# Will this change to a Trainium2 kernel pass its check?

The kernel runs 4 model parts in a row (lintf, samvit, mingru, tinystar) on the 8 cores of one Trainium2 chip. It is written with Tile and Bass and kept as a source tree under src/, which a build step joins into one file. The check builds it, runs it in the instruction-level simulator with the race detector on, and compares the outputs with a reference. The source before the change passes.

## The change

~~~diff
--- a/src/common/stream.py
+++ b/src/common/stream.py
@@ -10,7 +10,7 @@
     def __init__(self, program):
         self.nc = program.nc
         self.ring = [program.tc.alloc_semaphore(f"load{i}") for i in range(RING)]
-        self.order, self.issued = [], 0
+        self.order, self.issued, self.parked = [], 0, {}
         self.begin()
     def begin(self):
         self.count, self.live, self.done, self.flying = [0] * RING, {}, [], []
@@ -23,6 +23,11 @@
             self.issue(batch)
             if batch.name == name:
                 return
+    def park(self, batches):
+        self.parked |= {b.name: b for b in batches}
+    def unpark(self, *names):
+        for name in names:
+            self.issue(self.parked.pop(name))
     def hold(self, mark):
         if mark is not None:
             self.nc.sync.wait_ge(mark.sem, mark.count)
--- a/src/lintf/mix.py
+++ b/src/lintf/mix.py
@@ -50,6 +50,7 @@
 def stage(p, k, states):
     q = queries(p, k)
     residual(p)
+    p.stream.unpark("s.hank")
     spin(p, 4, 5)
     state = summed(p, states)
     mT = ratio(p, q, state)
--- a/src/lintf/mlp.py
+++ b/src/lintf/mlp.py
@@ -25,6 +25,7 @@
 def stage(p, x1):
     t, bank = p.t, p.bank[RESIDUAL]
     p.act.engine.preload_act_table(FN.Gelu_apprx_tanh)
+    p.stream.unpark("s.vec", "s.rows")
     spin(p, 4, 6)
     h2 = norm(p, x1)
     p.stream.through("s.wv", after=h2[0])
--- a/src/mingru/loads.py
+++ b/src/mingru/loads.py
@@ -3,15 +3,15 @@
 from src.mingru import config as C
 def batches(p):
     i, t = (lambda n: p.ins["mingru_" + n]), p.t
-    plain = lambda name, src: Batch("m." + name, pieces(t("m." + name), i(src).rearrange("(k p) n -> p k n", p=128), 0, i(src).shape[0] // 128, 4))
-    split = lambda name, src: Batch("m." + name, pieces(t("m." + name), tiled(i(src)), 0, 4, 1))
+    plain = lambda name, src: [Batch(f"m.{name}{c}", pieces(t("m." + name), i(src).rearrange("(k p) n -> p k n", p=128), 4 * c, 4 * c + 4, 4)) for c in range(i(src).shape[0] // 512)]
+    split = lambda name, src: [Batch(f"m.{name}{c}", pieces(t("m." + name), tiled(i(src)), 2 * c, 2 * c + 2, 1)) for c in range(2)]
     w = lambda name, src: Batch("m." + name, [(t("m." + name), tiled(i(src)))])
     row = lambda n: i(n).rearrange("(a n) -> a n", a=1)
     small = Batch("m.vec", tall_loads([i("b_u"), i("b_f")], t("m.vec")) + [
         (t("m.rows"), row("b_o")),
         (t("m.ga"), row("g_a").to_broadcast([C.OWN, C.WIDTH])),
         (t("m.gm"), row("g_m").to_broadcast([C.ROWS, C.WIDTH])),
-    ])
-    own = [small, w("wf", "w_f"), w("wu", "w_u"), w("wy", "w_y"), plain("wo", "w_o")]
-    return own, [split("gate", "w_mgate"), split("up", "w_mup"), plain("down", "w_mdown")]
+    ], "scalar")
+    own = [w("wf", "w_f"), w("wu", "w_u"), w("wy", "w_y"), *plain("wo", "w_o")]
+    return [small], own, split("gate", "w_mgate"), split("up", "w_mup"), plain("down", "w_mdown")
 
--- a/src/mingru/mlp.py
+++ b/src/mingru/mlp.py
@@ -22,25 +22,25 @@
 def stage(p, trail):
     t, rows = p.t, C.ROWS
     steps = [(r, t("m.gT")[:, r, :]) for r in range(8)]
-    x1 = onto(p, turned_product(p, p.bank[2], t("m.wo"), steps, rows, 4, [trail.there, p.stream.mark("m.wo")]), 2)
+    x1 = onto(p, turned_product(p, p.bank[2], t("m.wo"), steps, rows, 4, [trail.there, p.stream.mark("m.wo0", "m.wo1")]), 2)
     spin(p, 1, 6)
     root = t("root")[:, 0:1]
     m = mean_square(p, residual(p), t("m.xn2"), t("root")[:, 1:2], root, C.EPS, x1)
     xn = p.dve.after(m).scalar_tensor_tensor(t("m.xn2"), residual(p), root[:rows, :], t("m.gm"), ALU.mult, ALU.mult)
     (m,) = turn(p, t("m.xn2"), (0,), (FOUR,), xn)
     h2 = p.dve.after(m).tensor_copy(t("m.h2T"), bf16(p.bank[0])[:, 0 : 4 * rows].rearrange("p (k r) -> p k r", k=4))
-    p.stream.through("t.wv", after=h2)
+    p.stream.through("t.down", after=h2)
     hid = []
     for c, (gb, ub) in enumerate(RING):
         for b, w in ((gb, t("m.gate")), (ub, t("m.up"))):
             for n in range(4):
                 j = 4 * c + n
-                m = chain(p, p.bank[b].ap[:, n * rows : n * rows + rows], [(w[:, k, j * 128 : j * 128 + 128], t("m.h2T")[:, k, :]) for k in range(4)], [h2, p.stream.mark("m.gate", "m.up"), p.bank[b].free])
+                m = chain(p, p.bank[b].ap[:, n * rows : n * rows + rows], [(w[:, k, j * 128 : j * 128 + 128], t("m.h2T")[:, k, :]) for k in range(4)], [h2, p.stream.mark("m.gate0", "m.gate1", "m.up0", "m.up1"), p.bank[b].free])
             if b == gb:
                 view = lambda bank: bank.ap[:, 0 : 4 * rows].rearrange("p (n r) -> p n r", n=4)
                 g = p.act.after(m).activation(t("m.sg")[:, 4 * c : 4 * c + 4, :], view(p.bank[gb]), FN.Silu)
         hid.append(p.dve.after(m, g).tensor_tensor(t("m.hid")[:, 4 * c : 4 * c + 4, :], view(p.bank[ub]), t("m.sg")[:, 4 * c : 4 * c + 4, :], ALU.mult))
-    steps = [(t("m.hid")[:, j, :], t("m.down")[:, j, :], hid[j // 4], p.stream.mark("m.down")) for j in range(12)]
+    steps = [(t("m.hid")[:, j, :], t("m.down")[:, j, :], hid[j // 4], p.stream.mark(f"m.down{j // 4}")) for j in range(12)]
     m = chain(p, residual(p), steps, xn, part="next")
     return p.dve.after(m).tensor_copy(t("m.y2"), residual(p))
 
--- a/src/mingru/scan.py
+++ b/src/mingru/scan.py
@@ -18,6 +18,7 @@
     b = p.pool.after(a).tensor_scalar(feed, th, -0.5, 0.5, ALU.mult, ALU.add)
     d = p.dve.after(mu, b).scalar_tensor_tensor(feed, u, cols[:, 0:1], feed, ALU.add, ALU.mult)
     s = p.act.after(my).activation(side, y, FN.Silu)
+    p.bank[4].free, p.bank[5].free, p.bank[6].free = a, d, s
     d = p.dve.after(k, d).tensor_tensor_scan(trail, keep, feed, 0.0, ALU.mult, ALU.add)
     split = lambda x, first, n: x[:, first : first + 8 * n].rearrange("p (m s j) -> p s m j", s=8, j=4)
     for dst, first, n in ((slice(0, C.CRIT), 8 * C.REST, C.CRIT), (slice(C.CRIT, C.ROWS), 0, C.REST)):
--- a/src/samvit/loads.py
+++ b/src/samvit/loads.py
@@ -9,10 +9,12 @@
     halves = i("w_o").rearrange("(a k p) n -> a p k n", a=2, p=128)
     pick = lambda a: halves[bass.ds(a, 1), :, :, :].rearrange("a p k n -> (a p) k n")
     up, down = tiled(i("w_up")), tiled(i("w_down"))
+    small = [
+        Batch("s.hank", [(t("s.hank"), bass.AP(i("pos_bias").tensor, 384, [[1, 128], [1023, 6], [1, 128]]))], "scalar"),
+        Batch("s.vec", wide_loads([i(n) for n in C.WIDE], t("s.wide")) + tall_loads([i(n) for n in C.TALL], t("s.tall")) + wide_loads([i("b_up")], t("s.bias")), "scalar"),
+        Batch("s.rows", wide_loads([i(n) for n in C.ROWS], t("s.rows")), "scalar"),
+    ]
     first = [
-        Batch("s.vec", wide_loads([i(n) for n in C.WIDE], t("s.wide")) + tall_loads([i(n) for n in C.TALL], t("s.tall")) + wide_loads([i("b_up")], t("s.bias"))),
-        Batch("s.rows", wide_loads([i(n) for n in C.ROWS], t("s.rows"))),
-        Batch("s.hank", [(t("s.hank"), bass.AP(i("pos_bias").tensor, 384, [[1, 128], [1023, 6], [1, 128]]))]),
         w("wq", "w_q"),
         w("wk", "w_k"),
         w("wv", "w_v"),
@@ -20,7 +22,7 @@
         Batch("s.far", [(t("s.far"), pick(1 - half))]),
         *[Batch(f"s.up{c}", pieces(t("s.up"), up, 2 * c, 2 * c + 2, 1)) for c in range(3)],
     ]
-    return first, [
+    return small, first, [
         *[Batch(f"s.down{c}", pieces(t("s.down"), down, 6 * c, 6 * c + 6, 2)) for c in range(2)],
     ]
 
--- a/src/samvit/mlp.py
+++ b/src/samvit/mlp.py
@@ -41,10 +41,10 @@
 def stage(p, heads):
     t = p.t
     p.act.engine.preload_act_table(FN.Gelu_apprx_tanh)
+    p.stream.unpark("m.vec", "t.vec")
     x1 = projected(p, heads)
     spin(p, 4, 6)
     h2, xh = norm(p, x1)
-    p.stream.through("t.vec", after=h2[0])
     hid = up_gelu(p, t("s.hid"), t("s.h2T"), t("s.up"), t("s.cols"), C.BIAS_UP, (0, 1, 6, 7), h2, [p.stream.mark("s.up0", "s.up1", "s.up2")] * 3)
     for c, out in enumerate(halves(p, PARTIAL)):
         steps = [bias_row(p, t("s.half"), C.ROW_DOWN, C.COLS[c], 128)]
--- a/src/schedule.py
+++ b/src/schedule.py
@@ -27,12 +27,12 @@
 from src.tinystar import total as t_total
 PLAN = [*consts.PLAN, *slots.PLAN, *l_plan.PLAN, *s_plan.PLAN, *m_plan.PLAN, *t_plan.PLAN]
 def fill(p, core):
-    first, second = s_loads.batches(p, core)
-    m_own, m_late = m_loads.batches(p)
-    vec, kn, vn, t_first, t_late = t_loads.batches(p, core)
-    small, gates, wo = m_own[:1], m_own[1:4], m_own[4:]
-    gate, up, down = m_late
-    for batches in (first, second, gates, [kn], small, [vec], [gate, up], wo, [down], t_first, [vn], t_late):
+    s_small, first, second = s_loads.batches(p, core)
+    m_small, own, gate, up, down = m_loads.batches(p)
+    t_small, keys, values, t_first, t_late = t_loads.batches(p, core)
+    for small in (s_small, m_small, t_small):
+        p.stream.park(small)
+    for batches in (first, second, own[:3], keys, own[3:], gate, up, down, t_first, values, t_late):
         p.stream.add(batches)
 def ahead(p):
     ready = m_scan.ahead(p)
@@ -54,7 +54,7 @@
             nc.gpsimd.remote_dma_hostgen_rebase()
             k, mine = l_attend.stage(p)
             states = exchange.gather(p, "states", t("l.states"), t("l.mine").rearrange("p j f -> p (j f)"), mine)
-            p.stream.through("s.rows", after=states.here)
+            p.stream.through("l.down1", after=states.here)
             y = l_mlp.stage(p, l_mix.stage(p, k, states))
             s_attend.ahead(p)
             s_attend.prepare(p)
@@ -65,31 +65,32 @@
             folds = m_windows.prepare(p)
             mT = s_scores.stage(p, qk, v)
             heads = exchange.swap(p, "heads", t("s.other"), t("s.mT").rearrange("p j r -> p (j r)"), mT)
-            p.stream.through("s.down1", after=heads.here)
+            p.stream.through("m.gate1", after=heads.here)
             s_mlp.early(p, mT)
             part = s_mlp.stage(p, heads)
             exchange.to_first(p, "y0", [(slots.by_rank(p.gathered["y0"]), t("l.pair")[:, 1, :])], None)
             halves = exchange.scatter(p, "halves", t("s.halves"), t("s.part"), part, "R (m S j) c -> S (R m j) c", m=4, j=4)
-            p.stream.through("m.gate", after=halves.here)
+            p.stream.through("m.up0", after=halves.here)
+            doubled = t_keys.double(p)
+            t_keys.turn(p, range(0, 5), (6, 7, 4, 5), doubled)
             p.act.engine.preload_act_table(FN.Silu)
             piece, y1 = m_windows.stage(p, folds, halves.there)
             pieces = exchange.gather(p, "pieces", t("m.pieces"), t("m.piece").rearrange("p k r -> p (k r)"), piece)
-            p.stream.through("m.wo", after=pieces.here)
+            p.stream.through("m.down0", after=pieces.here)
             ready = ahead(p)
-            t_keys.turn(p, range(0, 12), (4, 5, 6, 7), t_keys.double(p))
+            t_keys.turn(p, range(5, 8), (4, 5, 6, 7), doubled)
             warm.spin(p, 1, 4)
             g = m_scan.stage(p, pieces, ready)
             trail = exchange.scatter(p, "trail", t("m.gT"), t("m.g"), g)
-            p.stream.through("m.down", after=trail.here)
+            p.stream.through("t.vn", after=trail.here)
             m_mlp.early(p)
-            warm.spin(p, 1, 10)
+            t_keys.turn(p, range(8, 12), (3, 4, 5, 6), doubled)
+            warm.spin(p, 1, 3)
             y2 = m_mlp.stage(p, trail)
             t_query.prepare(p)
-            p.stream.through("t.vn")
             q, k, v = t_query.stage(p, y2)
             exchange.to_first(p, "y1y2", [(slots.by_fours(p.gathered["y1"]), t("m.y1")), (slots.by_fours(p.gathered["y2"]), t("m.y2"))], [y1, y2])
             mT = t_attend.stage(p, q, k, v)
-            p.stream.hold(mT)
             h2 = t_mlp.project(p, mT)
             h2s = exchange.gather(p, "h2s", t("t.h2s"), t("t.h2T").rearrange("p k r -> p (k r)"), h2)
             warm.spin(p, 6, 10)
--- a/src/tinystar/loads.py
+++ b/src/tinystar/loads.py
@@ -25,18 +25,20 @@
     plain = lambda name, src: Batch("t." + name, [(t("t." + name), i(src).rearrange("(k p) n -> p k n", p=128))])
     row = lambda n: i(n).rearrange("(a n) -> a n", a=1)
     table = p.nc.inline_tensor(selection(), name="row_selection")
-    own = [
+    small = [
         Batch("t.vec", wide_loads([i(n) for n in C.WIDE], t("t.wide")) + tall_loads([i(n) for n in C.TALL], t("t.tall")) + wide_loads([i("b_up")], t("t.bias")) + [
             (t("t.rows")[0:1, :], row("b_o")),
             (t("t.rows")[1:2, :], row("b_down")),
             (t("t.rows")[2:3, 0:64], row("b_k")),
             (t("t.rows")[2:3, 64:128], row("b_k")),
             (t("t.rows")[3:4, 0:64], row("b_v")),
-            (t("t.pick"), table[bass.ds(core, 1), :, :].rearrange("a i n -> (a i) n")),
-        ]),
+        ], "scalar"),
+    ]
+    keys = [
+        Batch("t.pick", [(t("t.pick"), table[bass.ds(core, 1), :, :].rearrange("a i n -> (a i) n"))]),
         Batch("t.kn", cache(p, core, "k", t("t.kn"))),
-        Batch("t.vn", cache(p, core, "v", t("t.vn"))),
     ]
+    values = [Batch("t.vn", cache(p, core, "v", t("t.vn")))]
     first = [Batch("t.wq", split(t("t.wq"), "w_q")), Batch("t.wk", split(t("t.wk")[:, :, 0, :], "w_k")), Batch("t.wv", split(t("t.wv"), "w_v"))]
-    return *own, first, [plain("wo", "w_o"), Batch("t.up", [(t("t.up"), tiled(i("w_up")))]), Batch("t.down", [(t("t.down"), tiled(i("w_down")))])]
+    return small, keys, values, first, [plain("wo", "w_o"), Batch("t.up", [(t("t.up"), tiled(i("w_up")))]), Batch("t.down", [(t("t.down"), tiled(i("w_down")))])]
 
--- a/src/tinystar/query.py
+++ b/src/tinystar/query.py
@@ -11,7 +11,7 @@
     columns(p, t("t.cols"), parts, 3, p.stream.mark("t.vec"), p.act)
     pool.tensor_copy(t("t.swap")[:, 0:64], t("ident")[:, 64:128])
     pool.tensor_copy(t("t.swap")[:, 64:128], t("ident")[:, 0:64])
-    pool.after(p.stream.mark("t.vec")).tensor_copy(t("t.sel"), t("t.pick"))
+    pool.after(p.stream.mark("t.pick")).tensor_copy(t("t.sel"), t("t.pick"))
 def prepare(p):
     pool, t = p.pool, p.t
     p.act.engine.preload_act_table(FN.Exp)
@@ -36,7 +36,6 @@
     hT = affine(p, t("t.hT"), src, C.TILES_A, C.GAIN_A, C.BIAS_A, m)
     p.bank[0].free = hT
     p.doubled = p.dve.after(p.stream.mark("t.wk")).tensor_copy(t("t.wk")[:, :, 1, :], t("t.wk")[:, :, 0, :])
-    p.stream.through("t.down", after=hT)
     q, qb = None, p.bank[1]
     for j in range(6):
         q = chain(p, qb.ap[:, j * B : j * B + B], cols_by(t("t.hT"), t("t.wq"), slice(j * 128, j * 128 + 128)), [hT, p.stream.mark("t.wq")])
~~~

## Review

Nothing is printed yet but the change, which splits batches, parks some of them on a scalar queue, moves key turns and adds releases of three banks. How does src/common/stream.py issue a batch, count its semaphores, and pick the queue?

~~~text
$ cat -n src/common/stream.py | sed -n '1,80p'
1	from src.common.isa import F32
2	from src.common.lanes import Mark
3	RING = 32
4	IN_FLIGHT = 4_000_000
5	LARGE = 60_000
6	class Batch:
7	    def __init__(self, name, loads, queue="sync"):
8	        self.name, self.loads, self.queue = name, loads, queue
9	class Stream:
10	    def __init__(self, program):
11	        self.nc = program.nc
12	        self.ring = [program.tc.alloc_semaphore(f"load{i}") for i in range(RING)]
13	        self.order, self.issued = [], 0
14	        self.begin()
15	    def begin(self):
16	        self.count, self.live, self.done, self.flying = [0] * RING, {}, [], []
17	    def add(self, batches):
18	        self.order += batches
19	    def through(self, name, after=None):
20	        self.hold(after)
21	        while True:
22	            batch = self.order.pop(0)
23	            self.issue(batch)
24	            if batch.name == name:
25	                return
26	    def hold(self, mark):
27	        if mark is not None:
28	            self.nc.sync.wait_ge(mark.sem, mark.count)
29	    def issue(self, batch):
30	        large = size_of(batch.loads[0][0]) >= LARGE
31	        groups = [[load] for load in batch.loads] if large else [batch.loads]
32	        self.live[batch.name] = [self.load(group, getattr(self.nc, batch.queue)) for group in groups]
33	    def load(self, loads, engine):
34	        slot = self.issued % RING
35	        self.issued += 1
36	        if self.count[slot]:
37	            engine.wait_ge(self.ring[slot], self.count[slot])
38	        self.count[slot] += 16 * len(loads)
39	        mark = Mark(self.ring[slot], self.count[slot])
40	        if engine is self.nc.sync:
41	            self.make_room(sum(size_of(dst) for dst, _ in loads), mark)
42	        for dst, src in loads:
43	            engine.dma_start(out=dst, in_=src).then_inc(self.ring[slot], 16)
44	        self.done += [(mark, dst) for dst, _ in loads]
45	        return mark
46	    def make_room(self, size, mark):
47	        while self.flying and sum(n for n, _ in self.flying) + size > IN_FLIGHT:
48	            _, oldest = self.flying.pop(0)
49	            self.nc.sync.wait_ge(oldest.sem, oldest.count)
50	        self.flying.append((size, mark))
51	    def mark(self, *names):
52	        return [self.live.get(n) for n in names]
53	    def finish(self, done):
54	        for mark, ap in self.done:
55	            t = ap.tensor
56	            done.setdefault((mark.sem, mark.count), []).append(t[tuple(slice(None) for _ in t.shape)])
57	def size_of(ap):
58	    n = 4 if ap.dtype == F32 else 2
59	    for k in ap.shape:
60	        n *= k
61	    return n
~~~

Stream.load takes semaphore slot issued mod 32 and waits for its previous count on the issuing engine; mark (lines 51-52) returns None for a batch not yet issued, so a late issue silently drops a wait. What program order does src/schedule.py give to the stages, throughs and slot plans?

~~~text
$ cat -n src/schedule.py | sed -n '1,80p'
1	from contextlib import ExitStack
2	from src.common import consts, exchange, outputs, slots, warm
3	from src.common.isa import ALU, FN
4	from src.common.program import Program
5	from src.lintf import attend as l_attend
6	from src.lintf import loads as l_loads
7	from src.lintf import mix as l_mix
8	from src.lintf import mlp as l_mlp
9	from src.lintf import plan as l_plan
10	from src.mingru import config as m_config
11	from src.mingru import loads as m_loads
12	from src.mingru import mlp as m_mlp
13	from src.mingru import plan as m_plan
14	from src.mingru import scan as m_scan
15	from src.mingru import windows as m_windows
16	from src.samvit import attend as s_attend
17	from src.samvit import loads as s_loads
18	from src.samvit import mlp as s_mlp
19	from src.samvit import plan as s_plan
20	from src.samvit import scores as s_scores
21	from src.tinystar import attend as t_attend
22	from src.tinystar import keys as t_keys
23	from src.tinystar import loads as t_loads
24	from src.tinystar import mlp as t_mlp
25	from src.tinystar import plan as t_plan
26	from src.tinystar import query as t_query
27	from src.tinystar import total as t_total
28	PLAN = [*consts.PLAN, *slots.PLAN, *l_plan.PLAN, *s_plan.PLAN, *m_plan.PLAN, *t_plan.PLAN]
29	def fill(p, core):
30	    first, second = s_loads.batches(p, core)
31	    m_own, m_late = m_loads.batches(p)
32	    vec, kn, vn, t_first, t_late = t_loads.batches(p, core)
33	    small, gates, wo = m_own[:1], m_own[1:4], m_own[4:]
34	    gate, up, down = m_late
35	    for batches in (first, second, gates, [kn], small, [vec], [gate, up], wo, [down], t_first, [vn], t_late):
36	        p.stream.add(batches)
37	def ahead(p):
38	    ready = m_scan.ahead(p)
39	    t_query.ahead(p)
40	    p.dve.after(p.stream.mark("t.vec")).tensor_scalar(p.t("t.eighth"), p.t("t.rows")[0:2, :], 0.125, None, ALU.mult)
41	    return ready
42	def run(tc, ins, outs):
43	    with ExitStack() as stack, tc.manual_schedule():
44	        p = Program(tc, ins, outs, PLAN, stack)
45	        t, nc = p.t, p.nc
46	        p.stream.add(l_loads.batches(p))
47	        side = nc.vector.snap(nc.vector.partition_id() // 4)
48	        p.gathered = slots.gathered(p)
49	        with p.section("stack"):
50	            p.stream.through("l.rows2")
51	            core = nc.sync.partition_id()
52	            fill(p, core)
53	            consts.make(p)
54	            nc.gpsimd.remote_dma_hostgen_rebase()
55	            k, mine = l_attend.stage(p)
56	            states = exchange.gather(p, "states", t("l.states"), t("l.mine").rearrange("p j f -> p (j f)"), mine)
57	            p.stream.through("s.rows", after=states.here)
58	            y = l_mlp.stage(p, l_mix.stage(p, k, states))
59	            s_attend.ahead(p)
60	            s_attend.prepare(p)
61	            warm.spin(p, 0, 6)
62	            rows = exchange.swap(p, "rows", t("l.pair")[:, 0, :], t("l.pair")[:, 1, :], y)
63	            p.stream.through("s.far", after=rows.here)
64	            qk, v = s_attend.stage(p, side, [y, rows.there])
65	            folds = m_windows.prepare(p)
66	            mT = s_scores.stage(p, qk, v)
67	            heads = exchange.swap(p, "heads", t("s.other"), t("s.mT").rearrange("p j r -> p (j r)"), mT)
68	            p.stream.through("s.down1", after=heads.here)
69	            s_mlp.early(p, mT)
70	            part = s_mlp.stage(p, heads)
71	            exchange.to_first(p, "y0", [(slots.by_rank(p.gathered["y0"]), t("l.pair")[:, 1, :])], None)
72	            halves = exchange.scatter(p, "halves", t("s.halves"), t("s.part"), part, "R (m S j) c -> S (R m j) c", m=4, j=4)
73	            p.stream.through("m.gate", after=halves.here)
74	            p.act.engine.preload_act_table(FN.Silu)
75	            piece, y1 = m_windows.stage(p, folds, halves.there)
76	            pieces = exchange.gather(p, "pieces", t("m.pieces"), t("m.piece").rearrange("p k r -> p (k r)"), piece)
77	            p.stream.through("m.wo", after=pieces.here)
78	            ready = ahead(p)
79	            t_keys.turn(p, range(0, 12), (4, 5, 6, 7), t_keys.double(p))
80	            warm.spin(p, 1, 4)
~~~

The schedule gives the order: after the change m.wf to m.gate1 issue once heads.here is met, m.down1 to t.vn once trail.here is met. Placement is decided by plans that src/schedule.py joins in PLAN. Which addresses does src/mingru/plan.py give to the weights that now load earlier, after heads.here?

~~~text
$ cat -n src/mingru/plan.py | sed -n '1,80p'
1	from src.common.arena import pack
2	from src.common.isa import BF16, F32
3	FIRST, A, G, M, T = "l_attend", "m_scan", "m_gates", "m_mlp", "t_attend"
4	PLAN = [
5	    *pack("const", 1024, ("s_attend", M), [
6	        ("m.vec", (2, 128), BF16),
7	        ("m.cols", (128, 3), F32),
8	        ("m.rows", (1, 512), BF16),
9	        ("m.ga", (64, 512), BF16),
10	        ("m.gm", (40, 512), BF16),
11	        ("m.fold", (128, 64), BF16),
12	        ("m.order", (64, 40), BF16),
13	    ]),
14	    *pack("w3", 0, (FIRST, M), [
15	        ("m.wy", (128, 4, 128), BF16),
16	        ("m.wu", (128, 4, 128), BF16),
17	        ("m.wf", (128, 4, 128), BF16),
18	        ("m.wo", (128, 8, 512), BF16),
19	    ]),
20	    *pack("w1", 0, ("s_attend", M), [
21	        ("m.gate", (128, 4, 1536), BF16),
22	        ("m.up", (128, 4, 1536), BF16),
23	        ("m.down", (128, 12, 512), BF16),
24	    ]),
25	    *pack("act", 0, (A, T), [("m.y1", (64, 768), BF16)]),
26	    *pack("act", 2048, (A, M), [
27	        ("m.total", (64, 2), F32),
28	        ("m.junk", (64, 512), BF16),
29	        ("m.xn", (64, 512), BF16),
30	        ("m.piece", (128, 4, 48), BF16),
31	    ]),
32	    *pack("act", 5120, (A, M), [
33	        ("m.th", (128, 320), F32),
34	        ("m.keep", (128, 320), F32),
35	        ("m.feed", (128, 320), F32),
36	        ("m.trail", (128, 320), F32),
37	        ("m.side", (128, 320), F32),
38	        ("m.g", (128, 8, 40), BF16),
39	    ]),
40	    *pack("act", 12288, (A, T), [
41	        ("m.xn2", (40, 512), BF16),
42	        ("m.h2T", (128, 4, 40), BF16),
43	        ("m.sg", (128, 12, 40), F32),
44	        ("m.hid", (128, 12, 40), BF16),
45	        ("m.y2", (40, 512), BF16),
46	        ("m.yT", (128, 4, 40), BF16),
47	    ]),
48	]
~~~

Placement is decided by plans that src/schedule.py joins in PLAN. Which addresses does src/lintf/plan.py give, and which of its tiles could still be read when the parked loads land?

~~~text
$ cat -n src/lintf/plan.py | sed -n '1,80p'
1	from src.common.arena import pack
2	from src.common.isa import BF16, F32
3	A, M = "l_attend", "l_mlp"
4	PLAN = [
5	    *pack("const", 1024, (A, M), [
6	        ("l.wide_a", (2, 512), BF16),
7	        ("l.tall", (16, 128), BF16),
8	        ("l.cols", (128, 32), F32),
9	        ("l.rows", (5, 512), BF16),
10	    ]),
11	    *pack("recv", 16640, (A, M), [("l.wide_m", (2, 512), BF16)]),
12	    *pack("w1", 0, (A, M), [
13	        ("l.wk", (128, 4, 512), BF16),
14	        ("l.wv", (128, 4, 512), BF16),
15	        ("l.wq", (128, 4, 512), BF16),
16	        ("l.wo", (128, 4, 512), BF16),
17	        ("l.up", (128, 4, 2048), BF16),
18	        ("l.down", (128, 16, 512), BF16),
19	    ]),
20	    *pack("act", 0, (A, M), [
21	        ("l.x", (128, 512), BF16),
22	        ("l.xn", (128, 512), BF16),
23	        ("l.hT", (128, 4, 128), BF16),
24	        ("l.low", (128, 512), F32),
25	        ("l.exp", (128, 512), F32),
26	        ("l.k", (128, 512), BF16),
27	        ("l.v", (128, 8, 65), BF16),
28	        ("l.mine", (128, 4, 65), BF16),
29	        ("l.state", (128, 4, 65), BF16),
30	        ("l.qT", (128, 4, 128), BF16),
31	        ("l.den", (128, 2, 4, 1), F32),
32	        ("l.mix", (128, 8, 64), BF16),
33	        ("l.mT", (128, 4, 128), BF16),
34	        ("l.h2T", (128, 4, 128), BF16),
35	        ("l.hid", (128, 16, 128), BF16),
36	    ]),
37	]
~~~

The two plans share bytes in m.vec to m.gm against l.wide_a to l.rows (const 1024) and in w1. Hazards to test: these reuses, marks left as None, ring slots on two queues, banks 3 to 7 in the moved turns, the dropped hold. In src/tinystar/keys.py, which banks, engines and waits do double and turn use?

~~~text
$ cat -n src/tinystar/keys.py | sed -n '1,40p'
1	from src.common.turn import bf16
2	def turn(p, seqs, banks, ready=None):
3	    t = p.t
4	    for n, b in enumerate(seqs):
5	        bank = p.bank[banks[n % len(banks)]]
6	        dst = bf16(bank)[:, 0:384]
7	        for i in range(3):
8	            lane = p.pe.after(ready, p.stream.mark("t.kn"), bank.free)
9	            src = t("t.kn")[:, b, 2 * i : 2 * i + 2, :].rearrange("p j e -> p (j e)")
10	            m = (lane if i == 2 else lane.quiet).transpose(dst[:, i * 128 : i * 128 + 128], src, t("ident"))
11	        out = t("t.kT")[:, b, :, :].rearrange("p i n -> p (i n)")
12	        bank.free = p.dve.after(m).tensor_copy(out, dst) if n % 2 else p.act.after(m).copy(out, dst)
13	def double(p):
14	    t = p.t
15	    return p.dve.after(p.stream.mark("t.kn")).tensor_copy(t("t.kn")[64:128, :, 5, :], t("t.kn")[0:64, :, 5, :])
~~~

The scan change releases banks 4, 5 and 6 with a, d and s. Which engine reads each bank in src/mingru/scan.py, and do a, d and s come after those reads?

~~~text
$ cat -n src/mingru/scan.py | sed -n '1,60p'
1	from src.common.isa import ALU, FN
2	from src.common.mm import chain
3	from src.common.vectors import columns
4	from src.mingru import config as C
5	def ahead(p):
6	    t = p.t
7	    m = columns(p, t("m.cols")[:, 0:2], [(t("m.vec"), [slice(0, 128)])], 2, p.stream.mark("m.vec"), p.act)
8	    return p.pool.after(m).tensor_scalar(t("m.cols")[:, 2:3], t("m.cols")[:, 1:2], C.SHIFT, 0.5, ALU.add, ALU.mult)
9	def stage(p, pieces, columns_ready):
10	    t, cols = p.t, p.t("m.cols")
11	    f, u, y = (p.bank[b].ap[:, 0 : C.LENGTH] for b in (4, 5, 6))
12	    x = t("m.pieces").rearrange("p r (k m j) -> p k m r j", k=4, j=4)
13	    over = lambda w: [(w[:, k, :], x[:, k, 0:10, :, :]) for k in range(4)]
14	    mf, mu, my = chain(p, f, over(t("m.wf")), [pieces.there, p.stream.mark("m.wf", "m.wu", "m.wy"), [p.bank[b].free for b in (4, 5, 6)]]), chain(p, u, over(t("m.wu"))), chain(p, y, over(t("m.wy")))
15	    th, keep, feed, trail, side = (t("m." + n) for n in ("th", "keep", "feed", "trail", "side"))
16	    a = p.act.after(mf, columns_ready).activation(th, f, FN.Tanh, bias=cols[:, 2:3], scale=0.5)
17	    k = p.dve.after(a).tensor_scalar(keep, th, 0.5, 0.5, ALU.mult, ALU.add)
18	    b = p.pool.after(a).tensor_scalar(feed, th, -0.5, 0.5, ALU.mult, ALU.add)
19	    d = p.dve.after(mu, b).scalar_tensor_tensor(feed, u, cols[:, 0:1], feed, ALU.add, ALU.mult)
20	    s = p.act.after(my).activation(side, y, FN.Silu)
21	    d = p.dve.after(k, d).tensor_tensor_scan(trail, keep, feed, 0.0, ALU.mult, ALU.add)
22	    split = lambda x, first, n: x[:, first : first + 8 * n].rearrange("p (m s j) -> p s m j", s=8, j=4)
23	    for dst, first, n in ((slice(0, C.CRIT), 8 * C.REST, C.CRIT), (slice(C.CRIT, C.ROWS), 0, C.REST)):
24	        out = t("m.g")[:, :, dst].rearrange("p s (m j) -> p s m j", j=4)
25	        m = p.dve.after(d, s).tensor_tensor(out, split(trail, first, n), split(side, first, n), ALU.mult)
26	    return m
~~~

Bank 3 is new to the third turn, placed between m_mlp.early and m_mlp.stage. Which banks and waits do those two use in src/mingru/mlp.py?

~~~text
$ cat -n src/mingru/mlp.py | sed -n '1,50p'
1	from src.common.isa import ALU, FN
2	from src.common.mm import bias_row, chain
3	from src.common.norm import mean_square
4	from src.common.turn import bf16, turn
5	from src.common.thin import add_rows, turned_product
6	from src.common.vectors import FOUR
7	from src.common.warm import spin
8	from src.mingru import config as C
9	ALL = slice(0, 512)
10	RESIDUAL = 7
11	RING = ((1, 2), (3, 4), (5, 6))
12	def residual(p):
13	    return p.bank[RESIDUAL].ap[: C.ROWS, :]
14	def early(p):
15	    t = p.t
16	    chain(p, residual(p), [(t("m.order"), t("m.y1")[:, 0:512]), bias_row(p, t("m.rows"), 0, ALL, C.ROWS)], p.bank[RESIDUAL].free, part="first")
17	def onto(p, mark, bank):
18	    src, dst = p.bank[bank].ap[:, 0 : 4 * C.ROWS].rearrange("p (k r) -> p k r", k=4), p.t("m.yT")
19	    m = p.bank[bank].free = p.dve.after(mark).tensor_copy(dst, src)
20	    outs = [residual(p)[:, j * 128 : j * 128 + 128] for j in range(4)]
21	    return add_rows(p, outs, dst, m)
22	def stage(p, trail):
23	    t, rows = p.t, C.ROWS
24	    steps = [(r, t("m.gT")[:, r, :]) for r in range(8)]
25	    x1 = onto(p, turned_product(p, p.bank[2], t("m.wo"), steps, rows, 4, [trail.there, p.stream.mark("m.wo")]), 2)
26	    spin(p, 1, 6)
27	    root = t("root")[:, 0:1]
28	    m = mean_square(p, residual(p), t("m.xn2"), t("root")[:, 1:2], root, C.EPS, x1)
29	    xn = p.dve.after(m).scalar_tensor_tensor(t("m.xn2"), residual(p), root[:rows, :], t("m.gm"), ALU.mult, ALU.mult)
30	    (m,) = turn(p, t("m.xn2"), (0,), (FOUR,), xn)
31	    h2 = p.dve.after(m).tensor_copy(t("m.h2T"), bf16(p.bank[0])[:, 0 : 4 * rows].rearrange("p (k r) -> p k r", k=4))
32	    p.stream.through("t.wv", after=h2)
33	    hid = []
34	    for c, (gb, ub) in enumerate(RING):
35	        for b, w in ((gb, t("m.gate")), (ub, t("m.up"))):
36	            for n in range(4):
37	                j = 4 * c + n
38	                m = chain(p, p.bank[b].ap[:, n * rows : n * rows + rows], [(w[:, k, j * 128 : j * 128 + 128], t("m.h2T")[:, k, :]) for k in range(4)], [h2, p.stream.mark("m.gate", "m.up"), p.bank[b].free])
39	            if b == gb:
40	                view = lambda bank: bank.ap[:, 0 : 4 * rows].rearrange("p (n r) -> p n r", n=4)
41	                g = p.act.after(m).activation(t("m.sg")[:, 4 * c : 4 * c + 4, :], view(p.bank[gb]), FN.Silu)
42	        hid.append(p.dve.after(m, g).tensor_tensor(t("m.hid")[:, 4 * c : 4 * c + 4, :], view(p.bank[ub]), t("m.sg")[:, 4 * c : 4 * c + 4, :], ALU.mult))
43	    steps = [(t("m.hid")[:, j, :], t("m.down")[:, j, :], hid[j // 4], p.stream.mark("m.down")) for j in range(12)]
44	    m = chain(p, residual(p), steps, xn, part="next")
45	    return p.dve.after(m).tensor_copy(t("m.y2"), residual(p))
~~~

The first turn now stands after s_mlp.stage, the halves scatter and double, on banks 6, 7, 4, 5. Which banks does src/samvit/mlp.py leave in use there, and who frees them?

~~~text
$ cat -n src/samvit/mlp.py | sed -n '1,65p'
1	from src.common.gelu import up_gelu
2	from src.common.isa import ALU, FN
3	from src.common.mm import bias_row, chain
4	from src.common.norm import centred_halves, statistics
5	from src.common.turn import bf16, scaled, turn
6	from src.common.vectors import SIX
7	from src.common.warm import spin
8	from src.samvit import config as C
9	RESIDUAL, PARTIAL = 1, 2
10	def halves(p, pair):
11	    return [p.pairs[pair][:, 0, :], p.pairs[pair][:, 1, 0:256]]
12	def early(p, mT):
13	    t, x = p.t, p.t("s.x").rearrange("p a f -> p (a f)")
14	    for c, out in enumerate(halves(p, RESIDUAL)):
15	        cols = C.COLS[c]
16	        steps = [(t("ident"), x[:, C.CHUNKS[c]]), bias_row(p, t("s.rows"), C.ROW_O, cols, 128)]
17	        steps += [(t("s.mT")[:, k, :], t("s.own")[:, k, cols], mT) for k in range(3)]
18	        chain(p, out, steps, [p.bank[2].free, p.bank[3].free, p.stream.mark("s.own")], part="first")
19	def projected(p, heads):
20	    t = p.t
21	    other = t("s.other").rearrange("p (k r) -> p k r", k=3)
22	    for c, out in enumerate(halves(p, RESIDUAL)):
23	        x1 = chain(p, out, [(other[:, k, :], t("s.far")[:, k, C.COLS[c]]) for k in range(3)], [heads.there, p.stream.mark("s.far")], part="next")
24	    return x1
25	def norm(p, x1):
26	    t, cols = p.t, p.t("s.cols")
27	    row = p.pairs[RESIDUAL][:, :, :].rearrange("p a f -> p (a f)")[:, 0:768]
28	    root = statistics(p, row, C.COLS, t("stat"), t("mean"), t("root")[:, 0:1], C.EPS, x1)
29	    xn = centred_halves(p, t("s.xn"), p.pairs[RESIDUAL][:, :, :], t("mean"), t("root")[:, 0:1], t("root")[:, 1:2], root)
30	    turned = turn(p, t("s.xn"), (6, 0), (SIX[4:6], SIX[0:4]), xn)
31	    marks = []
32	    for lane, bank, m0, tiles in ((p.dve, 0, turned[1], range(0, 4)), (p.act, 6, turned[0], range(4, 6))):
33	        for n, k in enumerate(tiles):
34	            m = scaled(p, lane, t("s.h2T")[:, k, :], bf16(p.bank[bank])[:, n * 128 : n * 128 + 128],
35	                       C.column(cols, C.TILES_M, k, C.GAIN_M), C.column(cols, C.TILES_M, k, C.BIAS_M), m0)
36	        p.bank[bank].free = m
37	        marks.append(m)
38	    xh = p.act.after(xn).activation(t("s.xh"), row, FN.Copy, scale=0.5)
39	    p.bank[2 * RESIDUAL].free = p.bank[2 * RESIDUAL + 1].free = xh
40	    return marks, xh
41	def stage(p, heads):
42	    t = p.t
43	    p.act.engine.preload_act_table(FN.Gelu_apprx_tanh)
44	    x1 = projected(p, heads)
45	    spin(p, 4, 6)
46	    h2, xh = norm(p, x1)
47	    p.stream.through("t.vec", after=h2[0])
48	    hid = up_gelu(p, t("s.hid"), t("s.h2T"), t("s.up"), t("s.cols"), C.BIAS_UP, (0, 1, 6, 7), h2, [p.stream.mark("s.up0", "s.up1", "s.up2")] * 3)
49	    for c, out in enumerate(halves(p, PARTIAL)):
50	        steps = [bias_row(p, t("s.half"), C.ROW_DOWN, C.COLS[c], 128)]
51	        steps += [(t("s.hid")[:, j, :], t("s.down")[:, j, C.COLS[c]], hid[j], p.stream.mark(f"s.down{j // 6}")) for j in range(12)]
52	        m = chain(p, out, steps, p.bank[4 + c].free)
53	        m = p.bank[4 + c].free = p.dve.after(m, xh).tensor_tensor(t("s.part")[:, C.COLS[c]], out, t("s.xh")[:, C.COLS[c]], ALU.add)
54	    return m
~~~

Turn in keys.py waits for bank.free; scan.py a, d, s are the readers of banks 4, 5, 6; after up_gelu samvit/mlp.py sets free of 4 and 5 only, so 6 and 7 are still to be traced. Does src/common/gelu.py release these banks with the engine that reads them last?

~~~text
$ cat -n src/common/gelu.py | sed -n '1,50p'
1	from src.common.isa import FN
2	from src.common.vectors import hidden
3	PER_BANK = 4
4	def up_gelu(p, hid, xT, w, cols, bias, ring, ready, landed, per_bank=PER_BANK, plain=False):
5	    tiles, rows, deep = hid.shape[1], hid.shape[2], xT.shape[1]
6	    units = [slice(j * 128, j * 128 + 128) for j in range(tiles)] if plain else hidden(tiles)
7	    column = lambda j: bias + (j if plain else 2 * j)
8	    marks = []
9	    for g in range(0, tiles, per_bank):
10	        bank = p.bank[ring[(g // per_bank) % len(ring)]]
11	        mine = range(g, min(g + per_bank, tiles))
12	        for j in mine:
13	            for k in range(deep):
14	                lane = p.pe.after(ready, landed[g // per_bank], bank.free)
15	                last = j == mine[-1] and k == deep - 1
16	                m = (lane if last else lane.quiet).matmul(bank.ap[:, (j - g) * rows : (j - g + 1) * rows], w[:, k, units[j]], xT[:, k, :], start=k == 0, stop=k == deep - 1)
17	        for j in mine:
18	            marks.append(p.act.after(m).activation(hid[:, j, :], bank.ap[:, (j - g) * rows : (j - g + 1) * rows], FN.Gelu_apprx_tanh, bias=cols[:, column(j) : column(j) + 1]))
19	        bank.free = marks[-1]
20	    return marks
~~~

up_gelu sets bank.free to the last act mark at line 19, so the banks it uses close. Does src/common/vectors.py columns use a bank or the vec tiles beyond its mark, and when is the bank freed?

~~~text
$ cat -n src/common/vectors.py | sed -n '1,60p'
1	from src.common.isa import BF16
2	def every(step, k, start=0):
3	    return slice(start + k, start + 128 * step, step)
4	FOUR = [every(4, k) for k in range(4)]
5	SIX = [every(6, k) for k in range(6)]
6	JOINED = FOUR + [every(2, k, 512) for k in range(2)]
7	REPEATED = FOUR + [every(2, k) for k in range(2)]
8	def hidden(tiles):
9	    return [every(tiles, k) for k in range(tiles)]
10	def tiled(src, joined=False):
11	    if joined:
12	        return [src[0:512, :].rearrange("(p k) n -> p k n", k=4), src[512:768, :].rearrange("(p k) n -> p k n", k=2)]
13	    return src.rearrange("(p k) n -> p k n", p=128)
14	def pieces(tile, src, first, last, step):
15	    return [(tile[:, k : k + step, :], src[:, k : k + step, :]) for k in range(first, last, step)]
16	def wide_loads(vectors, stack):
17	    return [(stack[i : i + 1, : v.shape[0]], v.rearrange("(a n) -> a n", a=1)) for i, v in enumerate(vectors)]
18	def tall_loads(vectors, stack):
19	    loads, at = [], 0
20	    for v in vectors:
21	        n = v.shape[0] // 128
22	        loads.append((stack[at : at + n, :], v.rearrange("(a n) -> a n", n=128)))
23	        at += n
24	    assert at == stack.shape[0]
25	    return loads
26	def columns(p, cols, parts, bank, ready, lane):
27	    dst = p.bank[bank].ap.bitcast(BF16)
28	    at, todo = 0, [(stack, s) for stack, slices in parts for s in slices]
29	    for i, (stack, s) in enumerate(todo):
30	        rows = stack.shape[0]
31	        step = rows + rows % 2
32	        lane_ = p.pe.after(ready, p.ident_ready, p.bank[bank].free)
33	        m = (lane_ if i == len(todo) - 1 else lane_.quiet).transpose(dst[:, at : at + rows], stack[:, s], p.t("ident")[:rows, :rows])
34	        at += step
35	    src = dst[:, 0:at]
36	    out = lane.after(m).copy(cols[:, 0:at], src) if lane is p.act else lane.after(m).tensor_copy(cols[:, 0:at], src)
37	    p.bank[bank].free = out
38	    return out
~~~

columns frees its bank at line 37. The first waits for s.hank, s.vec and s.rows stand in src/samvit/attend.py. Which lines come before the marks, and does a tile in const or w2 get read without one?

~~~text
$ cat -n src/samvit/attend.py | sed -n '1,55p'
1	from concourse import bass
2	from src.common.isa import ALU, FN
3	from src.common.mm import bias_row, chain, cols_by, rows_by
4	from src.common.norm import centred, statistics
5	from src.common.turn import bf16, scaled, turn
6	from src.common.vectors import JOINED, REPEATED, SIX, columns, hidden
7	from src.common.warm import spin
8	from src.samvit import config as C
9	EVEN, ODD = 5, 6
10	Q_BANKS, K_BANKS = (2, 3, 7), (0, 1, 2)
11	def ahead(p):
12	    parts = [(p.t("s.wide"), JOINED), (p.t("s.wide"), SIX), (p.t("s.tall"), [slice(0, 128)]), (p.t("s.bias"), hidden(12))]
13	    columns(p, p.t("s.cols"), parts, 1, p.stream.mark("s.vec"), p.act)
14	def prepare(p):
15	    t = p.t
16	    p.act.engine.preload_act_table(FN.Exp)
17	    p.dve.after(p.stream.mark("s.rows")).tensor_scalar(t("s.half")[:2, :], t("s.rows")[:2, :], 0.5, None, ALU.mult)
18	    for par, b in enumerate((EVEN, ODD)):
19	        chain(p, p.bank[b].ap[:, 0:384], [(t("flip"), t("s.hank")[:, par::2, :])], [p.bank[b].free, p.stream.mark("s.hank")], part="first")
20	def norm(p, side, rows):
21	    t, cols = p.t, p.t("s.cols")
22	    x = t("l.pair")[:, bass.ds(side, 1), :]
23	    root = statistics(p, x, [(slice(None), c) for c in C.CHUNKS], t("stat"), t("mean"), t("root")[:, 0:1], C.EPS, rows)
24	    xn = centred(p, t("s.xn")[:, 0:512].rearrange("p (a f) -> p a f", a=1), x, t("mean"), t("root")[:, 0:1], root)
25	    p.dve.tensor_copy(t("s.x"), x)
26	    spin(p, 4, 3)
27	    turned = turn(p, t("s.xn")[:, 0:512], (1, 0), (REPEATED[4:6], REPEATED[0:4]), xn)[::-1]
28	    marks = []
29	    for lane, bank, tiles in ((p.dve, 0, range(0, 4)), (p.act, 1, range(4, 6))):
30	        for n, i in enumerate(tiles):
31	            m = scaled(p, lane, t("s.hT")[:, i, :], bf16(p.bank[bank])[:, n * 128 : n * 128 + 128],
32	                       C.column(cols, C.TILES_A, i, C.GAIN_A), C.column(cols, C.TILES_A, i, C.BIAS_A), turned[bank])
33	        p.bank[bank].free = m
34	        marks.append(m)
35	    return marks
36	def project(p, hT):
37	    t, cols = p.t, p.t("s.cols")
38	    vb = p.bank[4]
39	    for j in range(3):
40	        s = slice(j * 128, j * 128 + 128)
41	        qb, kb = p.bank[Q_BANKS[j]], p.bank[K_BANKS[j]]
42	        q = chain(p, qb.ap[:, 0:128], cols_by(t("s.hT"), t("s.wq"), s), [hT, p.stream.mark("s.wq"), qb.free])
43	        q = p.dve.after(q).tensor_scalar(t("s.qT")[:, j, :], qb.ap[:, 0:128], cols[:, C.BIAS_Q + j : C.BIAS_Q + j + 1], C.SCALE, ALU.add, ALU.mult)
44	        k = chain(p, kb.ap[:, 0:128], cols_by(t("s.hT"), t("s.wk"), s), [p.stream.mark("s.wk"), kb.free])
45	        k = p.act.after(k).activation(t("s.kT")[:, j, :], kb.ap[:, 0:128], FN.Identity, bias=cols[:, C.BIAS_K + j : C.BIAS_K + j + 1])
46	        qb.free, kb.free = q, k
47	    v = chain(p, vb.ap[:, 0:384], rows_by(t("s.hT"), t("s.wv"), slice(0, 384)) + [bias_row(p, t("s.rows"), C.ROW_V, slice(0, 384), 128)], [p.stream.mark("s.wv", "s.rows"), vb.free])
48	    v = p.dve.after(v).tensor_copy(t("s.v"), vb.ap[:, 0:384].rearrange("p (h f) -> p h f", h=6))
49	    vb.free = v
50	    p.stream.through("s.up2", after=hT[0])
51	    return [q, k], v
52	def stage(p, side, rows):
53	    return project(p, norm(p, side, rows))
~~~

samvit/attend.py reads marks after the unparks. up_gelu with 12 tiles reaches banks 0, 1, 6 alone: who last reads bank 7 in src/samvit/scores.py?

~~~text
$ cat -n src/samvit/scores.py | sed -n '1,70p'
1	from src.common.isa import ALU, FN, X
2	from src.common.turn import bf16
3	from src.common.warm import spin
4	from src.samvit.attend import EVEN, ODD
5	MIX = 7
6	def scores(p, par, qk):
7	    t, lo, bank = p.t, par * 64, p.bank[(EVEN, ODD)[par]]
8	    for j in range(3):
9	        lane = p.pe.after(qk)
10	        m = (lane if j == 2 else lane.quiet).matmul(bank.ap[:, j * 128 : j * 128 + 128], t("s.qT")[lo : lo + 64, j, :], t("s.kT")[lo : lo + 64, j, :], start=False, stop=True, skip_group_check=True)
11	    return m
12	def softmax(p, par, m):
13	    t, bank = p.t, p.bank[(EVEN, ODD)[par]]
14	    s = bank.ap[:, 0:384].rearrange("p (j r) -> p j r", j=3)
15	    top, total, pr = t("s.top")[:, par, :], t("s.sum")[:, par, :], t("s.pr")[:, par, :, :]
16	    m = p.dve.after(m).tensor_reduce(top, s, X, ALU.max, negate=True)
17	    for j in range(3):
18	        m = p.act.after(m).activation(pr[:, j, :], s[:, j, :], FN.Exp, bias=top[:, j : j + 1], accum_out=total[:, j : j + 1])
19	    bank.free = m
20	    return m
21	def normalise(p, par, m):
22	    t = p.t
23	    total, pr = t("s.sum")[:, par, :], t("s.pr")[:, par, :, :]
24	    m = p.dve.after(m).reciprocal(total, total)
25	    marks = [p.dve.after(m).tensor_scalar(pr[:, j, :], pr[:, j, :], total[:, j : j + 1], None, ALU.mult) for j in range(3)]
26	    return marks
27	def mixed(p, par, marks, v):
28	    t, bank = p.t, p.bank[par]
29	    dst = bf16(bank)[:, 0:384].rearrange("p (j r) -> p j r", j=3)
30	    for j in range(3):
31	        lane = p.pe.after(marks[j], bank.free)
32	        m = (lane if j == 2 else lane.quiet).transpose(dst[:, j, :], t("s.pr")[:, par, j, :], t("ident"))
33	    if par == 0:
34	        m = p.dve.after(m).tensor_copy(t("s.prT")[:, par, :, :], dst)
35	    else:
36	        m = p.act.after(m).copy(t("s.prT")[:, par, :, :], dst)
37	    bank.free = m
38	    return m
39	def stage(p, qk, v):
40	    t, out = p.t, p.bank[MIX].ap[:, 0:384].rearrange("p (j r) -> p j r", j=3)
41	    raw = [scores(p, par, qk) for par in range(2)]
42	    spin(p, 4, 6)
43	    raised = [softmax(p, par, raw[par]) for par in range(2)]
44	    turned = [mixed(p, 0, normalise(p, 0, raised[0]), v)]
45	    spin(p, 4, 3)
46	    turned.append(mixed(p, 1, normalise(p, 1, raised[1]), v))
47	    spin(p, 4, 3)
48	    for par in range(2):
49	        for j in range(3):
50	            lane = p.pe.after(turned[par], v, p.bank[MIX].free)
51	            last = par == 1 and j == 2
52	            m = (lane if last else lane.quiet).matmul(out[par * 64 : par * 64 + 64, j, :], t("s.v")[:, 2 * j + par, :], t("s.prT")[:, par, j, :], start=True, stop=True)
53	    return p.dve.after(m).tensor_copy(t("s.mT"), out)
~~~

scores.py frees no bank 7, yet line 53 is its last reader and s_mlp.early (samvit/mlp.py lines 17-18) waits that mT on PE before the first turn, so bank 7 closes. The dropped hold stays open: its effect at the section end was not read. Does the changed kernel pass?

## Verdict

1. The change parks small batches for the scalar queue, splits the mingru weights, loads the weights and caches at other points, splits the key turns and drops hold(mT).
2. Marks: stream.py line 52 gives None before issue. s.hank, s.vec and s.rows are issued in lintf, before samvit/attend.py lines 13-19; t.vec before query.py line 11; t.pick and t.kn before their readers by through m.gate1. The new mingru names match the batches.
3. Bytes: m.gate and m.up reuse lintf bytes of w1 after heads.here and halves.here. m.vec reuses const 1024 from act, whose earlier waits in scores.py follow lintf.
4. Ring: a reused slot is waited for on the issuing engine (stream.py lines 36-37), always for an earlier issue, so no cycle appears.
5. Banks: up_gelu frees 6, samvit/mlp.py line 53 frees 4 and 5, bank 7 is covered by the mT wait in early. In scan.py a, d, s are the readers of 4, 5, 6; columns frees 3; the ring in mingru/mlp.py waits for each free.
6. The bank reuse weighs most and is ordered. Open: the dropped hold, since the end of the section in the library was not read; likely harmless, as the loads are all issued by then.

Forecast: passes.

## The check

~~~text
tile_stack_lintf_samvit_mingru_tinystar.py: 46 modules, 1596 lines
Relative error of output 0 in the simulator: 2.730e-03
Relative error of output 1 in the simulator: 4.127e-03
Relative error of output 2 in the simulator: 5.169e-03
Relative error of output 3 in the simulator: 6.181e-03
1 passed
~~~

## What the pass rests on

The check passed with all four outputs within 6.2e-03. The safety of the moved third turn rests on the releases of banks 4, 5 and 6 in scan.py, since m_mlp.early waits for bank 7 alone. Without that line, does the detector report the transposes against the gate reads?

The line in src/mingru/scan.py gives banks 4, 5 and 6 the marks a, d and s of the act, dve and act readers of the gate sums. The third key turn (seqs 8 to 11, banks 3, 4, 5, 6) now stands on PE after the scan with m_mlp.early between, which waits for bank 7 alone. Without the line bank.free holds the marks of the second turn, met before the scan, so the PE transposes into banks 4, 5 and 6 are unordered with the Tanh, the scalar_tensor_tensor and the Silu that read them. This should be a data race on PSUM.

~~~diff
--- a/src/mingru/scan.py
+++ b/src/mingru/scan.py
@@ -18,7 +18,6 @@
     b = p.pool.after(a).tensor_scalar(feed, th, -0.5, 0.5, ALU.mult, ALU.add)
     d = p.dve.after(mu, b).scalar_tensor_tensor(feed, u, cols[:, 0:1], feed, ALU.add, ALU.mult)
     s = p.act.after(my).activation(side, y, FN.Silu)
-    p.bank[4].free, p.bank[5].free, p.bank[6].free = a, d, s
     d = p.dve.after(k, d).tensor_tensor_scan(trail, keep, feed, 0.0, ALU.mult, ALU.add)
     split = lambda x, first, n: x[:, first : first + 8 * n].rearrange("p (m s j) -> p s m j", s=8, j=4)
     for dst, first, n in ((slice(0, C.CRIT), 8 * C.REST, C.CRIT), (slice(C.CRIT, C.ROWS), 0, C.REST)):
~~~

The build succeeds and the run stops with a PsumBankConflict on PSUM bank 4, between a PE transpose of the third key turn and the Tanh read of the act in mingru/scan.py.

~~~text
tile_stack_lintf_samvit_mingru_tinystar.py: 46 modules, 1595 lines
E   concourse.bass_interp.WorkerRaceCondition: Worker process crashed during simulation: 1 (exit code 1), 2 (exit code 1), 3 (exit code 1), 4 (exit code 1), 5 (exit code 1), 6 (exit code 1), 7 (exit code 1), 8 (exit code 1)
E   Worker 1 raised bass_rust.PsumBankConflict: PSUM bank conflict (core 0): PE WRITE(pair2) and the earlier Activation READ(pair2) both use PSUM bank 4, partitions 0-31, and nothing orders them: the earlier instruction is Activation instruction #104 and engine PE is only synchronized with Activation instructions through #103. Two engines may not access one 2048-byte PSUM bank within the same 32-partition quadrant at the same time, reads included and whether or not their bytes overlap (here partitions 0-127 on Activation and 0-127 on PE): the bank is one single-ported RAM per partition and the hardware does not arbitrate. On trn2 the NEFF runs to completion and NRT reports TRAINIUM_NC_ERROR_TYPE_PSUM_COLLISION (NRT_EXEC_COMPLETED_WITH_ERR, code 1004), a colliding read can return corrupted data and a colliding Activation or DVE write is mostly dropped; measured for every pairing of a PE write, an Activation read or write and a DVE read or write in one block, clean across quadrants and across banks. Order the two with a semaphore wait, or put them on different banks. (neuron-cc's sched
E   Prior Instruction I-2505 : ACT Activation wait:S[lane_pool]>=15 out=[dt.float32@timed_kernel/m.th_2498_set:[[320, 128], [1, 320]]] in=[dt.float32@pair2_set:[[1024, 128], [1, 320]], dt.float32@timed_kernel/m.cols_2421_set+2:[[3, 128], [1, 1]], 0.5, 0] func=ActivationFunctionType.Tanh  update:S[lane_act]++1 layer=timed_kernel
E   Current Instruction I-2570 :  PE Matmult out=[dt.bfloat16@pair2_set:[[2048, 128], [1, 128]]] in=[dt.bfloat16@timed_kernel/ident_164_set:[[128, 128], [1, 128]], dt.bfloat16@timed_kernel/t.kn_156_set+3456:[[4608, 128], [1, 128]]] start_tensor_calc=True stop_tensor_calc=True is_transpose=True tile_size=(128, 128) tile_position=(0, 0)  layer=timed_kernel
E   Prior READ AP: PhysicalAccessPattern(ap=[[1024, 128], [1, 320]], offset=0, dtype=dt.float32, dynamic_ap_info=None, memref='pair2', memsetref='pair2_set', shape_register=None, bass_ap=None)
E   Current WRITE AP: PhysicalAccessPattern(ap=[[2048, 128], [1, 128]], offset=0, dtype=dt.bfloat16, dynamic_ap_info=None, memref='pair2', memsetref='pair2_set', shape_register=None, bass_ap=None)
E   Prior Instruction Traceback:
E     File "test_sim_stack_lintf_samvit_mingru_tinystar.py", line 1161, in test_tile_stack_lintf_samvit_mingru_tinystar
E       _rtest()
E     File "test_sim_stack_lintf_samvit_mingru_tinystar.py", line 867, in test_tile_stack_lintf_samvit_mingru_tinystar
E       _ret = tile_stack_lintf_samvit_mingru_tinystar_kernel(tc, ins, outs)
E     File "src/main.py:16, in tile_stack_lintf_samvit_mingru_tinystar_kernel
E       schedule__run(tc, ins, outs)
E     File "src/schedule.py:83, in schedule__run
E       g = mingru_scan__stage(p, pieces, ready)
E     File "src/mingru/scan.py:16, in mingru_scan__stage
E       a = p.act.after(mf, columns_ready).activation(th, f, common_isa__FN.Tanh, bias=cols[:, 2:3], scale=0.5)
E     File "src/common/lanes.py:38, in <lambda>
E       return lambda *args, **how: self.issue(op, True, args, how)
E     File "src/common/lanes.py:30, in issue
E       inst = getattr(self.engine, op)(*args, **how)
E   Current Instruction Traceback:
E     File "test_sim_stack_lintf_samvit_mingru_tinystar.py", line 1161, in test_tile_stack_lintf_samvit_mingru_tinystar
E       _rtest()
E     File "test_sim_stack_lintf_samvit_mingru_tinystar.py", line 867, in test_tile_stack_lintf_samvit_mingru_tinystar
E       _ret = tile_stack_lintf_samvit_mingru_tinystar_kernel(tc, ins, outs)
E     File "src/main.py:16, in tile_stack_lintf_samvit_mingru_tinystar_kernel
E       schedule__run(tc, ins, outs)
E     File "src/schedule.py:87, in schedule__run
E       tinystar_keys__turn(p, range(8, 12), (3, 4, 5, 6), doubled)
E     File "src/tinystar/keys.py:10, in tinystar_keys__turn
E       m = (lane if i == 2 else lane.quiet).transpose(dst[:, i * 128 : i * 128 + 128], src, t("ident"))
E     File "src/common/lanes.py:9, in <lambda>
E       return lambda *args, **how: self.lane.issue(op, False, args, how)
E     File "src/common/lanes.py:30, in issue
E       inst = getattr(self.engine, op)(*args, **how)
E   (The other workers' errors are in this exception's `raised`, and on stderr.)
1 failed
~~~

## Why

The third key turn writes banks 3, 4, 5 and 6 from PE after the scan, and keys.py lets each write wait for bank.free. The added line in src/mingru/scan.py makes a, d and s, the marks of the act and dve readers, the releases of banks 4, 5 and 6. Without it worker 1 raised PsumBankConflict: PE's write to bank 4 against the Tanh read, act's #104, with PE synchronized only through #103. No run isolates banks 5 and 6, the parked loads or the dropped hold.

In these runs the next PE write to bank 4 after the Tanh failed without a wait covering that read, and held with a wait for its mark a or, before the change, for h2 from dve, which had itself waited for a.

Read before the verdict: src/common/stream.py:1-80, src/schedule.py:1-80, src/mingru/plan.py:1-80, src/lintf/plan.py:1-80, src/tinystar/keys.py:1-40, src/mingru/scan.py:1-60, src/mingru/mlp.py:1-50, src/samvit/mlp.py:1-65, src/common/gelu.py:1-50, src/common/vectors.py:1-60, src/samvit/attend.py:1-55, src/samvit/scores.py:1-70.
